# Will this change to a Trainium2 kernel pass its check?

The kernel runs 3 model parts in a row (vitl, musicgen, llama1b) on the 8 cores of one Trainium2 chip. It is written with Tile and Bass and kept as a source tree under src/, which a build step joins into one file. The check builds it, runs it in the instruction-level simulator with the race detector on, and compares the outputs with a reference. The source before the change passes.

## The change

~~~diff
--- a/src/common/consts.py
+++ b/src/common/consts.py
@@ -33,8 +33,10 @@
     for name in ("picks", "pick16", "odd", "own"):
         t = v.memset(c[name][:], 0.0)
     t.then_inc(s.dve, 1)
-    v.wait_ge(s.dve, n.dve + 2)
-    v.wait_ge(s.gp, n.gp + 2)
+    return n._replace(gp=n.gp + 3, dve=n.dve + 2)
+def build_picks(k, n):
+    nc, c, s = k.nc, k.sb, k.s
+    v = nc.vector
     with nc.allow_low_precision("sums of one 1 and zeros"):
         for i in range(NT):
             v.reduce_sum(c["picks"][:, i, J * i : J * i + J], c["ident"][:].rearrange("p (r j) -> p j r", j=J), axis=AX.X)
@@ -43,5 +45,5 @@
         src = c["ident"][:, 64 * h : 64 * h + 32].rearrange("p (i j o) -> p i j o", i=2, o=2)[:, :, :, 1]
         t = v.tensor_copy(c["odd"][:, h, :16].rearrange("p (i j) -> p i j", j=8), src)
     t.then_inc(s.dve, 1)
-    return n._replace(gp=n.gp + 3, dve=n.dve + 3)
+    return n._replace(dve=n.dve + 1)
 
--- a/src/common/mlp.py
+++ b/src/common/mlp.py
@@ -5,7 +5,7 @@
 DOWN = (7, 1, 2, 3, 4, 5)
 def up(k, n, w, first, parts, piece, leave):
     nc, sb, s = k.nc, k.sb, k.s
-    warm.idle(k, 14)
+    warm.idle(k, 8)
     nc.tensor.wait_ge(s.dve, n.dve)
     for a in range(2):
         slot = (piece + a) % AG_SLOTS
@@ -26,17 +26,24 @@
     nc, sb, s = k.nc, k.sb, k.s
     for load in range(first, first + parts):
         nc.tensor.wait_ge(s.load[load % RING], 16 * (load // RING + 1))
-    nc.tensor.wait_ge(*hidden)
     if tell:
         nc.gpsimd.wait_ge(s.pe, n.pe)
         exchange.tell(k, s.ag_free, release=[sb[f"ag{piece_in % AG_SLOTS}"][:], sb[f"ag{(piece_in + 1) % AG_SLOTS}"][:]])
         n = n._replace(tx=n.tx + 1)
+    def product(i, h, m):
+        return nc.tensor.matmul(k.ps[:, DOWN[2 * i + h], :], lhsT=sb["hid"][:, m, 128 * i : 128 * i + 128], rhs=sb[w][:, m, HALF * h : HALF * h + HALF], start=m == 0, stop=m == 3)
+    for h in range(2):
+        for m in range(3):
+            if h == 0:
+                nc.tensor.wait_ge(*hidden(m))
+            product(0, h, m)
+    nc.tensor.wait_ge(*hidden(3))
     for i in range(NT):
         for h in range(2):
+            for m in range(3 if i == 0 else 0, 4):
+                t = product(i, h, m)
+            t.then_inc(s.pe, 1)
             bank = k.ps[:, DOWN[2 * i + h], :]
-            for m in range(4):
-                t = nc.tensor.matmul(bank, lhsT=sb["hid"][:, m, 128 * i : 128 * i + 128], rhs=sb[w][:, m, HALF * h : HALF * h + HALF], start=m == 0, stop=m == 3)
-            t.then_inc(s.pe, 1)
             engine, copy, sem = (nc.vector, nc.vector.tensor_copy, s.dve) if h == 0 else (nc.scalar, nc.scalar.copy, s.act)
             engine.wait_ge(s.pe, n.pe + 2 * i + h + 1)
             copy(sb["part"][:, i, HALF * h : HALF * h + HALF], bank).then_inc(sem, 1)
@@ -47,7 +54,7 @@
             nc.gpsimd.wait_ge(s.rs_free, 16 * ((piece + i) // RS_SLOTS))
         exchange.scatter(k, sb[f"rs{slot}"][:], sb["part"][:, i, :], s.rs[slot], "R (S j) c -> S (R j) c")
     nc.tensor.wait_ge(s.dve, n.dve + 1)
-    warm.idle(k, 12)
+    warm.idle(k, 6)
     return n._replace(pe=n.pe + 6, act=n.act + 3, dve=n.dve + 3, tx=n.tx + 3)
 def collect(k, n, piece, tell):
     nc, sb, s = k.nc, k.sb, k.s
--- a/src/common/norm_rows.py
+++ b/src/common/norm_rows.py
@@ -29,7 +29,7 @@
     nc.gpsimd.tensor_tensor(mv[low, 3:4], mv[low, 2:3], sb["neghalf"][low, :], ALU.pow).then_inc(s.gp, 1)
     for a in range(2):
         nc.tensor.matmul(k.ps[:, 1 + a, 0:256], lhsT=shift, rhs=sb["sel8"][:, 2 * a : 2 * a + 2, :, :].rearrange("q k n l -> q (k n l)"), start=True, stop=False)
-    warm.idle(k, 9)
+    warm.idle(k, 6)
     nc.tensor.wait_ge(s.dve, n.dve + 7)
     for a in range(2):
         for b in range(2):
--- a/src/common/qkv.py
+++ b/src/common/qkv.py
@@ -1,6 +1,6 @@
 from src.common.sems import RING
 from src.common.shapes import ACT, ALU, KT, T, natural
-def run(k, n, w, first, rhs, order, when, bias=None):
+def run(k, n, w, first, rhs, order, when, banks, bias=None):
     nc, sb, s = k.nc, k.sb, k.s
     for j, name in enumerate(w):
         nc.tensor.wait_ge(s.load[(first + j) % RING], 16 * ((first + j) // RING + 1))
@@ -8,7 +8,7 @@
             if j == 0:
                 for sem, value in when.get(kk, ()):
                     nc.tensor.wait_ge(sem, value)
-            src, acc = rhs(kk), k.ps[:, 4 + j, :T]
+            src, acc = rhs(kk), k.ps[:, banks[j], :T]
             if len(src.shape) > 2:
                 acc = natural(acc)
             t = nc.tensor.matmul(acc, lhsT=sb[name][:, kk, :], rhs=src, start=a == 0, stop=a == KT - 1)
@@ -23,10 +23,10 @@
     nc.scalar.wait_ge(s.pe, n.pe + 1)
     for h in range(2):
         H = slice(64 * h, 64 * h + 64)
-        leave("act", sb["q2"][H, h, :], k.ps[H, 4, :T], 0, H).then_inc(s.act, 1)
+        leave("act", sb["q2"][H, h, :], k.ps[H, banks[0], :T], 0, H).then_inc(s.act, 1)
     nc.vector.wait_ge(s.pe, n.pe + 2)
-    leave("dve", sb["kT"][:], k.ps[:, 5, :T], 1, slice(0, 128)).then_inc(s.dve, 1)
+    leave("dve", sb["kT"][:], k.ps[:, banks[1], :T], 1, slice(0, 128)).then_inc(s.dve, 1)
     nc.scalar.wait_ge(s.pe, n.pe + 3)
-    leave("act", sb["vT"][:], k.ps[:, 6, :T], 2, slice(0, 128)).then_inc(s.act, 1)
+    leave("act", sb["vT"][:], k.ps[:, banks[2], :T], 2, slice(0, 128)).then_inc(s.act, 1)
     return n._replace(pe=n.pe + 3, act=n.act + 3, dve=n.dve + 1)
 
--- a/src/llama1b/config.py
+++ b/src/llama1b/config.py
@@ -1,5 +1,5 @@
 EPS = 1e-6
-GATE, UP, DOWN = 28, 32, 36
+GATE, UP, DOWN = 36, 44, 52
 VEC = 4
 SLOTS, OUT = 128, 96
 CHUNKS = 4
--- a/src/llama1b/down.py
+++ b/src/llama1b/down.py
@@ -9,7 +9,7 @@
     slot = lambda c: sb[f"rs{cfg.REDUCE + c // 2}"][:, HALF * (c % 2) : HALF * (c % 2) + HALF]
     for c in range(cfg.CHUNKS):
         nc.tensor.matmul(k.ps[32 * c : 32 * c + 32, 0, :], lhsT=sb["odd"][:, c % 2, :], rhs=sb["y1"][:], start=True, stop=False)
-    for load in range(cfg.DOWN, cfg.DOWN + 4):
+    for load in range(cfg.DOWN, cfg.DOWN + 8):
         nc.tensor.wait_ge(s.load[load % RING], 16 * (load // RING + 1))
     nc.tensor.wait_ge(s.dve, n.dve)
     for c in range(cfg.CHUNKS):
--- a/src/llama1b/gate_up.py
+++ b/src/llama1b/gate_up.py
@@ -9,27 +9,25 @@
         engine.wait_ge(s.dve, n.dve)
         engine.tensor_tensor(sb[f"lh{half}"][:], sb["lhall"][:], g, ALU.mult).then_inc(sem, 1)
     slots = lambda t: t.rearrange("p r (i j) -> p i r j", i=2)
-    for m in range(8):
-        for up in range(2):
-            acc = k.ps[:, 3 + 2 * (m % 2) + up, 0:128]
-            if m == 0:
-                for load in range(cfg.UP if up else cfg.GATE, (cfg.UP if up else cfg.GATE) + 4):
+    acc = lambda up, m: k.ps[:, 3 + 2 * up + m % 2, 128 * (m // 2) : 128 * (m // 2) + 128]
+    for up, (w, first) in enumerate((("l_wgate", cfg.GATE), ("l_wup", cfg.UP))):
+        for m in range(8):
+            if m >= 2:
+                nc.tensor.wait_ge(*((s.dve, n.dve + m) if up else (s.act, n.act + m - 1)))
+            for kk in range(16):
+                if m == 0 and kk % 2 == 0:
+                    load = first + kk // 2
                     nc.tensor.wait_ge(s.load[load % RING], 16 * (load // RING + 1))
-            if m >= 2 and not up:
-                nc.tensor.wait_ge(s.dve, n.dve + m)
-            for kk in range(16):
                 if m == 0 and not up and kk % 8 == 0:
                     nc.tensor.wait_ge(*((s.gp, n.gp + 1) if kk else (s.dve, n.dve + 1)))
-                t = nc.tensor.matmul(acc.rearrange("p (i r j) -> p i r j", i=2, r=8), lhsT=sb["l_wup" if up else "l_wgate"][:, kk, 128 * m : 128 * m + 128],
+                t = nc.tensor.matmul(acc(up, m).rearrange("p (i r j) -> p i r j", i=2, r=8), lhsT=sb[w][:, kk, 128 * m : 128 * m + 128],
                                      rhs=slots(sb[f"lh{kk // 8}"][:, :, kk % 8, :]), start=kk == 0, stop=kk == 15)
             t.then_inc(s.pe, 1)
-        gate, up_acc = (k.ps[:, 3 + 2 * (m % 2) + up, 0:128] for up in range(2))
-        nc.scalar.wait_ge(s.pe, n.pe + 2 * m + 1)
-        if m >= 2:
-            nc.scalar.wait_ge(s.dve, n.dve + m)
-        nc.scalar.activation(sb["sl"][:, m % 2, :], gate, ACT.Silu).then_inc(s.act, 1)
-        nc.vector.wait_ge(s.pe, n.pe + 2 * m + 2)
+    for m in range(8):
+        nc.scalar.wait_ge(s.pe, n.pe + m + 1)
+        nc.scalar.activation(sb["sl"][:, m, :], acc(0, m), ACT.Silu).then_inc(s.act, 1)
+        nc.vector.wait_ge(s.pe, n.pe + 8 + m + 1)
         nc.vector.wait_ge(s.act, n.act + m + 1)
-        nc.vector.tensor_tensor(sb["hidT"][:, m, :], up_acc, sb["sl"][:, m % 2, :], ALU.mult).then_inc(s.dve, 1)
+        nc.vector.tensor_tensor(sb["hidT"][:, m, :], acc(1, m), sb["sl"][:, m, :], ALU.mult).then_inc(s.dve, 1)
     return n._replace(pe=n.pe + 16, act=n.act + 8, dve=n.dve + 9, gp=n.gp + 1)
 
--- a/src/llama1b/norm.py
+++ b/src/llama1b/norm.py
@@ -30,7 +30,7 @@
     v.tensor_copy(mv[up, 3:4], mv[low, 3:4]).then_inc(s.dve, 1)
     v.wait_ge(s.dve, n.dve + 6)
     v.tensor_scalar(sb["scale"][:, 0:32].rearrange("p (h t) -> p h t", h=2), sb["odd"][:, :, :16], mv[:, 3:4], None, ALU.mult).then_inc(s.dve, 1)
-    warm.idle(k, 10)
+    warm.idle(k, 6)
     nc.tensor.wait_ge(s.dve, n.dve + 7)
     for q in range(4):
         t = nc.tensor.matmul(k.ps[:, 1, 32 * q : 32 * q + 32], lhsT=y1[:, 128 * q : 128 * q + 128], rhs=sb["scale"][:, 0:32], start=True, stop=True)
--- a/src/llama1b/plan.py
+++ b/src/llama1b/plan.py
@@ -7,14 +7,14 @@
     "l_wgate": ([128, 16, 1024], BF, 0), "l_wup": ([128, 16, 1024], BF, 32 * KB), "l_wdn": ([128, 8, 2048], BF, 64 * KB)}
 FRONT, FRONT_END = arena.stack(plan.LAYERS, [
     ("lh", [128, KT, 16], BF), ("lhall", [128, CORES, KT, 16], BF), ("lh0", [128, CORES, KT, 16], BF), ("lh1", [128, CORES, KT, 16], BF),
-    ("sl", [128, 2, 128], BF), ("hidT", [128, 8, 128], BF), ("fin", [128, HALF], BF)])
+    ("sl", [128, 8, 128], BF), ("hidT", [128, 8, 128], BF), ("fin", [128, HALF], BF)])
 BACK, BACK_END = arena.stack(plan.TABLE["q2"][2], [("lpart", [128, 2048], BF), *((f"y2_{c}", [128, HALF], BF) for c in range(cfg.CHUNKS))])
 assert BACK_END <= plan.TABLE["rec"][2]
 GAIN, END = arena.stack(plan.LAYERS + 21 * KB, [("gv", [16, 128], BF), ("gcol", [128, 16], FP)])
 TABLE = WEIGHTS | FRONT | BACK | GAIN
 def loads(k):
     rows = ((cfg.GATE, "l_wgate", "gate"), (cfg.UP, "l_wup", "up"), (cfg.DOWN, "l_wdn", "down"))
-    return [x for at, name, c in rows for x in parts(at, k.sb[name][:], tiles(k.io["llama1b_w_" + c]), 4)]
+    return [x for at, name, c in rows for x in parts(at, k.sb[name][:], tiles(k.io["llama1b_w_" + c]), 8)]
 def vectors(k):
     return [(k.sb["gv"][:], k.io["llama1b_g_m"].rearrange("(k p) -> k p", p=128))]
 
--- a/src/musicgen/attention.py
+++ b/src/musicgen/attention.py
@@ -4,8 +4,8 @@
 from src.musicgen import config as cfg
 def run(k, n):
     s, sb = k.s, k.sb
-    warm.idle(k, 14)
-    n = qkv.run(k, n, ("m_wq", "m_wk", "m_wv"), cfg.WQ, lambda kk: tile(k, cfg.GATHER_IN, kk), PIECE_TILES[0] + PIECE_TILES[1], arrivals(k, cfg.GATHER_IN))
+    warm.idle(k, 8)
+    n = qkv.run(k, n, ("m_wq", "m_wk", "m_wv"), cfg.WQ, lambda kk: tile(k, cfg.GATHER_IN, kk), PIECE_TILES[0] + PIECE_TILES[1], arrivals(k, cfg.GATHER_IN), (4, 5, 6))
     n = attend.run(k, n, causal=True)
     k.nc.gpsimd.wait_ge(s.dve, n.dve)
     exchange.scatter(k, sb["mixall1"][:, :384].rearrange("p (r l) -> p r l", r=8), sb["mixT"][:], s.mix[1], "R p S t -> S p R t")
--- a/src/musicgen/config.py
+++ b/src/musicgen/config.py
@@ -1,7 +1,7 @@
 EPS = 1e-5
 MK = 6
-MEM, WCK, WCV = 8, 9, 10
-WQ, WO, WCQ, WCO, WUP, WDN = 15, 18, 20, 22, 24, 26
+MEM, WCK, WCV = 10, 11, 12
+WQ, WO, WCQ, WCO, WUP, WDN = 17, 20, 24, 28, 32, 34
 VEC = 3
 GATHER_IN, GATHER_MLP, REDUCE = 2, 4, 3
 
--- a/src/musicgen/cross.py
+++ b/src/musicgen/cross.py
@@ -7,7 +7,7 @@
     nc, sb, s = k.nc, k.sb, k.s
     nc.tensor.wait_ge(s.act, n.act - 1)
     nc.tensor.wait_ge(s.dve, n.dve - 1)
-    for load in (cfg.WCQ, cfg.WCQ + 1):
+    for load in range(cfg.WCQ, cfg.WCQ + 4):
         nc.tensor.wait_ge(s.load[load % RING], 16 * (load // RING + 1))
     for r in range(CORES):
         for a, kk in enumerate(ORDER):
--- a/src/musicgen/mlp.py
+++ b/src/musicgen/mlp.py
@@ -8,7 +8,7 @@
         nc.scalar.wait_ge(s.pe, n.pe + m + 1)
         nc.scalar.activation(sb["hid"][:, m, :], k.ps[:, 3 + m, :T], ACT.Gelu_apprx_tanh).then_inc(s.act, 1)
     n = mlp.up(k, n, "m_wup", cfg.WUP, 2, cfg.GATHER_MLP, leave)._replace(act=n.act + 4)
-    n = mlp.down(k, n, "m_wdn", cfg.WDN, 2, cfg.REDUCE, (s.act, n.act), piece_in=cfg.GATHER_MLP, tell=False)
+    n = mlp.down(k, n, "m_wdn", cfg.WDN, 2, cfg.REDUCE, lambda m: (s.act, n.act - 3 + m), piece_in=cfg.GATHER_MLP, tell=False)
     nc.scalar.preload_act_table(ACT.Silu)
     return n
 
--- a/src/musicgen/plan.py
+++ b/src/musicgen/plan.py
@@ -22,9 +22,9 @@
             Load(cfg.WCK, sb["m_wck"][:], tiles(io["musicgen_w_ck"])), Load(cfg.WCV, sb["m_wcv"][:], tiles(io["musicgen_w_cv"]))]
 def loads(k):
     sb, io = k.sb, k.io
-    two = lambda at, c: parts(at, sb["m_w" + c][:], tiles(io["musicgen_w_" + {"up": "up", "dn": "down"}.get(c, c)]), 2)
+    some = lambda at, c, count: parts(at, sb["m_w" + c][:], tiles(io["musicgen_w_" + {"dn": "down"}.get(c, c)]), count)
     out = [Load(cfg.WQ + j, sb["m_w" + c][:], tiles(io["musicgen_w_" + c])) for j, c in enumerate("qkv")]
-    return out + two(cfg.WO, "o") + two(cfg.WCQ, "cq") + two(cfg.WCO, "co") + two(cfg.WUP, "up") + two(cfg.WDN, "dn")
+    return out + some(cfg.WO, "o", 4) + some(cfg.WCQ, "cq", 4) + some(cfg.WCO, "co", 4) + some(cfg.WUP, "up", 2) + some(cfg.WDN, "dn", 2)
 def vectors(k):
     io, sb, out = k.io, k.sb, []
     for i, c in enumerate("acm"):
--- a/src/musicgen/project.py
+++ b/src/musicgen/project.py
@@ -4,7 +4,7 @@
     nc, s, sb = k.nc, k.s, k.sb
     rows.residual(k, ["y0"])
     nc.tensor.wait_ge(s.mix[1], 16)
-    n = rows.project(k, n, "mixall1", "m_wo", cfg.WO, 2)
+    n = rows.project(k, n, "mixall1", "m_wo", cfg.WO, 4)
     src = k.ps[:, rows.BANK, :]
     n = norm_rows.run(k, n, src, (s.pe, n.pe), cfg.EPS, sb["gain2"][:], sb["shift2"][:], sb["mine0"])
     nc.scalar.wait_ge(s.dve, n.dve - 3)
--- a/src/musicgen/project_cross.py
+++ b/src/musicgen/project_cross.py
@@ -5,7 +5,7 @@
     nc, s, sb = k.nc, k.s, k.sb
     rows.residual(k, ["hi", "lo"])
     nc.tensor.wait_ge(s.dve, n.dve)
-    n = rows.project(k, n, "cmix", "m_wco", cfg.WCO, 2)
+    n = rows.project(k, n, "cmix", "m_wco", cfg.WCO, 4)
     src = k.ps[:, rows.BANK, :]
     n = norm_rows.run(k, n, src, (s.pe, n.pe), cfg.EPS, sb["gain3"][:], sb["shift3"][:], sb["mine1"])
     n = send(k, n, "mine1", cfg.GATHER_MLP)
--- a/src/schedule.py
+++ b/src/schedule.py
@@ -17,28 +17,28 @@
     nc, s = k.nc, k.s
     with section(k, "vitl", s.done[0]):
         nc.scalar.preload_act_table_set(EXP_LN)
-        stream.issue(k, w[0:8])
+        stream.issue(k, w[0:10])
         stream.vectors(k, nc.scalar, v_cfg.VEC_IN, v_plan.vectors_in(k))
         n = consts.build(k, n)
         nc.scalar.wait_ge(s.dve, 2)
         stream.vectors(k, nc.scalar, v_cfg.VEC_OWN, own_rows(k))
         stream.vectors(k, nc.scalar, v_cfg.VEC_MID, v_plan.vectors_mid(k))
         nc.tensor.wait_ge(s.dve, 1)
-        warm.idle(k, 24)
+        warm.idle(k, 16)
         n = v_norm.run(k, n)
         nc.gpsimd.wait_ge(s.pe, n.pe)
         exchange.tell(k, s.entered, release=[k.sb["x"][:], k.sb["xn"][:]])
         n = n._replace(tx=1)
-        stream.issue(k, w[8:15], after=[(s.pe, n.pe)])
+        stream.issue(k, w[10:20], after=[(s.pe, n.pe)])
         n = v_attention.run(k, n)
         n = m_source.run(k, n)
-        warm.idle(k, 8)
-        stream.issue(k, w[15:19], after=[(s.mix[0], 16)])
+        warm.idle(k, 4)
+        stream.issue(k, w[20:22], after=[(s.mix[0], 16)])
         stream.vectors(k, nc.sync, m_cfg.VEC, m_plan.vectors(k))
         n = v_project.run(k, n)
-        stream.issue(k, w[19:21], after=[(s.ag[1], 16)])
+        stream.issue(k, w[22:25], after=[(s.ag[1], 16)])
         n = v_mlp.run(k, n)
-        stream.issue(k, w[21:22], after=[(s.rs[2], 16)])
+        stream.issue(k, w[25:26], after=[(s.rs[2], 16)])
         n = v_out.run(k, n)
         close(k, n)
     return n
@@ -46,20 +46,21 @@
     nc, s = k.nc, k.s
     with section(k, "musicgen", s.done[1], [(s.stored[0], "y0all")]):
         n = m_norm.run(k, n)
+        nc.gpsimd.wait_ge(s.ag[3], 16)
         n = outputs.send(k, n, "y0", "y0all", s.rows[0])
-        stream.issue(k, w[22:28], after=[(s.ag[3], 16)])
+        stream.issue(k, w[26:32], after=[(s.ag[3], 16)])
         n = m_attention.run(k, n)
-        warm.idle(k, 10)
+        warm.idle(k, 5)
         nc.gpsimd.wait_ge(s.rows[0], 96)
         nc.gpsimd.nop().then_inc(s.stored[0], 1)
-        stream.issue(k, w[28:33], after=[(s.mix[1], 16)])
+        stream.issue(k, w[32:44], after=[(s.mix[1], 16)])
         n = m_project.run(k, n)
         n = m_cross.queries(k, n)
         n = m_cross.run(k, n)
         n = m_project_cross.run(k, n)
-        stream.issue(k, w[33:35], after=[(s.ag[1], 32)])
+        stream.issue(k, w[44:48], after=[(s.ag[1], 32)])
         n = m_mlp.run(k, n)
-        stream.issue(k, w[35:36], after=[(s.rs[1], 32)])
+        stream.issue(k, w[48:49], after=[(s.rs[1], 32)])
         stream.vectors(k, nc.sync, l_cfg.VEC, l_plan.vectors(k))
         n = m_out.run(k, n)
         close(k, n)
@@ -70,9 +71,10 @@
     with section(k, "llama1b", s.done[2], [(s.stored[1], "y1all")] + [(s.stored[2 + c], f"y2_{c}") for c in chunks]):
         n = l_norm.run(k, n)
         n = l_norm.gain(k, n)
+        nc.gpsimd.wait_ge(s.lh, 16)
         n = outputs.send(k, n, "y1", "y1all", s.rows[1])
-        stream.issue(k, w[36:40], after=[(s.lh, 16)])
-        warm.idle(k, 12)
+        stream.issue(k, w[49:60], after=[(s.lh, 16)])
+        warm.idle(k, 6)
         n = l_gate_up.run(k, n)
         nc.gpsimd.wait_ge(s.rows[1], 96)
         nc.gpsimd.nop().then_inc(s.stored[1], 1)
--- a/src/vitl/attention.py
+++ b/src/vitl/attention.py
@@ -1,10 +1,12 @@
-from src.common import attend, exchange, qkv
+from src.common import attend, consts, exchange, qkv
 from src.common.shapes import ALU, KT
 from src.vitl import config as cfg
+from src.vitl.norm_in import LEAVE, count
 def run(k, n):
     s, sb = k.s, k.sb
-    when = {kk: [(s.act, n.act - 3 + kk // 2)] if kk % 2 == 0 else [(s.dve, n.dve - 3 + kk // 2)] for kk in range(KT)}
-    n = qkv.run(k, n, ("v_wq", "v_wk", "v_wv"), cfg.WQ, lambda kk: sb["hT"][:, kk, :], range(KT), when, bias=sb["vcol"][:, 16:19])
+    when = {kk: [(s.act, n.act - 3 + count(kk, 0)) if e == 0 else (s.dve, n.dve - 5 + count(kk, 1))] for kk, e in enumerate(LEAVE)}
+    n = qkv.run(k, n, ("v_wq", "v_wk", "v_wv"), cfg.WQ, lambda kk: sb["hT"][:, kk, :], range(KT), when, (0, 1, 2), bias=sb["vcol"][:, 16:19])
+    n = consts.build_picks(k, n)
     n = attend.run(k, n, causal=False)
     k.nc.gpsimd.wait_ge(s.dve, n.dve)
     k.nc.gpsimd.wait_ge(s.entered, 16)
--- a/src/vitl/config.py
+++ b/src/vitl/config.py
@@ -1,5 +1,5 @@
 EPS = 1e-5
-X, WQ, WO, WUP, WDN = 0, 3, 6, 11, 13
+X, WQ, WO, WUP, WDN = 0, 3, 6, 13, 15
 VEC_IN, VEC_OWN, VEC_MID = 0, 1, 2
 SIGMOID = 1.702
 
--- a/src/vitl/mlp.py
+++ b/src/vitl/mlp.py
@@ -14,7 +14,7 @@
         nc.vector.wait_ge(s.act, n.act + m + 1)
         nc.vector.scalar_tensor_tensor(hid[:, m, :], bank, vcol[:, 19 + m : 20 + m], sig[:, m % 2, :], ALU.add, ALU.mult).then_inc(s.dve, 1)
     n = mlp.up(k, n, "v_wup", cfg.WUP, 2, 0, leave)._replace(act=n.act + 4, dve=n.dve + 4)
-    n = mlp.down(k, n, "v_wdn", cfg.WDN, 2, 0, (s.dve, n.dve), piece_in=0, tell=True)
+    n = mlp.down(k, n, "v_wdn", cfg.WDN, 2, 0, lambda m: (s.dve, n.dve - 3 + m), piece_in=0, tell=True)
     nc.scalar.preload_act_table_set("natural_log_exp_and_others")
     return n
 
--- a/src/vitl/norm_in.py
+++ b/src/vitl/norm_in.py
@@ -1,44 +1,51 @@
-from src.common.shapes import ACT, ALU, KT, NT, narrow
+from src.common.shapes import ACT, ALU, D, KT, NT
 from src.vitl import config as cfg
-NORMED = (8, 12, 13)
-def turned(k, kk):
-    bank, at = kk % 2 + 2 * (kk // 4), 384 * (kk // 2 % 2)
-    return narrow(k, bank)[:, at : at + 384]
+LEAVE = (0, 1, 1, 0, 1, 1, 0, 1)
+def count(k, engine):
+    return sum(e == engine for e in LEAVE[: k + 1])
 def run(k, n):
     nc, sb, s = k.nc, k.sb, k.s
     x, xn, st, mv, vcol = (sb[c] for c in ("x", "xn", "st_in", "mv_in", "vcol"))
     ident = sb["ident"]
-    def norm(i):
-        nc.vector.wait_ge(s.gp, n.gp + i + 1)
-        nc.vector.tensor_scalar(xn[:, i, :], x[:, i, :], mv[:, i, 0:1], mv[:, i, 3:4], ALU.subtract, ALU.mult).then_inc(s.dve, 1)
-    for i in range(NT):
-        nc.vector.wait_ge(s.load[cfg.X + i], 16)
-        nc.vector.bn_stats(st[:, i, 0:6], x[:, i, 0:512])
-        nc.vector.bn_stats(st[:, i, 6:12], x[:, i, 512:1024]).then_inc(s.dve, 1)
-        nc.vector.wait_ge(s.dve, n.dve + 4 * i + 1)
-        nc.vector.bn_aggr(mv[:, i, 0:2], st[:, i, :]).then_inc(s.dve, 1)
-        nc.vector.wait_ge(s.dve, n.dve + 4 * i + 2)
-        nc.vector.tensor_scalar(mv[:, i, 2:3], mv[:, i, 1:2], cfg.EPS, None, ALU.add).then_inc(s.dve, 1)
-        nc.gpsimd.wait_ge(s.dve, n.dve + 4 * i + 3)
-        nc.gpsimd.tensor_tensor(mv[:, i, 3:4], mv[:, i, 2:3], sb["neghalf"][:], ALU.pow).then_inc(s.gp, 1)
-        if i == 0:
-            nc.vector.wait_ge(s.pe, n.pe + 1)
-            nc.vector.tensor_copy(vcol[:, 0:23], narrow(k, 4)[:, 0:23]).then_inc(s.dve, 1)
-        else:
-            norm(i - 1)
-    norm(NT - 1)
+    v, a, g = nc.vector, nc.scalar, nc.gpsimd
+    a.wait_ge(s.load[cfg.X + 2], 16)
+    a.activation(xn[:, 2, :], x[:, 2, :], ACT.Identity, scale=-1.0 / D, accum_out=mv[:, 2, 0:1]).then_inc(s.act, 1)
+    a.wait_ge(s.act, n.act + 1)
+    a.activation(xn[:, 2, :], x[:, 2, :], ACT.Square, bias=mv[:, 2, 0:1], accum_out=mv[:, 2, 1:2]).then_inc(s.act, 1)
+    g.wait_ge(s.act, n.act + 2)
+    g.tensor_scalar(mv[:, 2, 2:3], mv[:, 2, 1:2], 1.0 / D, cfg.EPS, ALU.mult, ALU.add).then_inc(s.gp, 1)
+    g.wait_ge(s.gp, n.gp + 1)
+    g.tensor_tensor(mv[:, 2, 3:4], mv[:, 2, 2:3], sb["neghalf"][:], ALU.pow).then_inc(s.gp, 1)
+    for i in range(2):
+        v.wait_ge(s.load[cfg.X + i], 16)
+        v.bn_stats(st[:, i, 0:6], x[:, i, 0:512])
+        v.bn_stats(st[:, i, 6:12], x[:, i, 512:1024]).then_inc(s.dve, 1)
+        v.wait_ge(s.dve, n.dve + 2 * i + 1)
+        v.bn_aggr(mv[:, i, 0:2], st[:, i, :]).then_inc(s.dve, 1)
+        g.wait_ge(s.dve, n.dve + 2 * i + 2)
+        g.tensor_scalar(mv[:, i, 2:3], mv[:, i, 1:2], cfg.EPS, None, ALU.add).then_inc(s.gp, 1)
+        g.wait_ge(s.gp, n.gp + 2 * i + 3)
+        g.tensor_tensor(mv[:, i, 3:4], mv[:, i, 2:3], sb["neghalf"][:], ALU.pow).then_inc(s.gp, 1)
+    v.wait_ge(s.pe, n.pe + 1)
+    v.tensor_copy(vcol[:, 0:23], k.ps[:, 7, 384:407]).then_inc(s.dve, 1)
+    for at, i, op in ((2, 2, ALU.add), (4, 0, ALU.subtract), (6, 1, ALU.subtract)):
+        v.wait_ge(s.gp, n.gp + at)
+        v.tensor_scalar(xn[:, i, :], x[:, i, :], mv[:, i, 0:1], mv[:, i, 3:4], op, ALU.mult).then_inc(s.dve, 1)
     nc.tensor.wait_ge(s.gp, n.gp - 1)
     nc.tensor.wait_ge(s.vec[cfg.VEC_IN], 16 * 6)
-    nc.tensor.transpose(narrow(k, 4)[:, 0:23], sb["vp"][:], ident[:23, :23]).then_inc(s.pe, 1)
-    for i in range(NT):
-        nc.tensor.wait_ge(s.dve, n.dve + NORMED[i])
+    nc.tensor.matmul(k.ps[:, 7, 384:407], lhsT=sb["vp"][:], rhs=ident[:23, :23], start=True, stop=True).then_inc(s.pe, 1)
+    for a_, i in enumerate((2, 0, 1)):
+        nc.tensor.wait_ge(s.dve, n.dve + 6 + a_)
         for kk in range(KT):
-            t = nc.tensor.transpose(turned(k, kk)[:, 128 * i : 128 * i + 128], xn[:, i, 128 * kk : 128 * kk + 128], ident[:])
+            t = nc.tensor.matmul(k.ps[:, kk, 128 * i : 128 * i + 128], lhsT=xn[:, i, 128 * kk : 128 * kk + 128], rhs=ident[:], start=True, stop=True)
         t.then_inc(s.pe, 1)
-    nc.scalar.wait_ge(s.pe, n.pe + 4)
-    nc.vector.wait_ge(s.pe, n.pe + 4)
-    for kk in range(0, KT, 2):
-        nc.scalar.activation(sb["hT"][:, kk, :], turned(k, kk), ACT.Identity, bias=vcol[:, 8 + kk : 9 + kk], scale=vcol[:, kk : kk + 1]).then_inc(s.act, 1)
-        nc.vector.tensor_scalar(sb["hT"][:, kk + 1, :], turned(k, kk + 1), vcol[:, kk + 1 : kk + 2], vcol[:, 9 + kk : 10 + kk], ALU.mult, ALU.add).then_inc(s.dve, 1)
-    return n._replace(pe=n.pe + 4, act=n.act + 4, dve=n.dve + 17, gp=n.gp + 3)
+    a.wait_ge(s.pe, n.pe + 4)
+    v.wait_ge(s.pe, n.pe + 4)
+    for kk, engine in enumerate(LEAVE):
+        gain, bias, src = vcol[:, kk : kk + 1], vcol[:, 8 + kk : 9 + kk], k.ps[:, kk, 0:384]
+        if engine == 0:
+            a.activation(sb["hT"][:, kk, :], src, ACT.Identity, bias=bias, scale=gain).then_inc(s.act, 1)
+        else:
+            v.tensor_scalar(sb["hT"][:, kk, :], src, gain, bias, ALU.mult, ALU.add).then_inc(s.dve, 1)
+    return n._replace(pe=n.pe + 4, act=n.act + 5, dve=n.dve + 13, gp=n.gp + 6)
 
--- a/src/vitl/plan.py
+++ b/src/vitl/plan.py
@@ -19,7 +19,7 @@
     sb, io = k.sb, k.io
     out = [Load(cfg.X + i, sb["x"][:, i, :], io["vitl_x"][128 * i : 128 * i + 128, :]) for i in range(NT)]
     out += [Load(cfg.WQ + j, sb["v_w" + c][:], tiles(io["vitl_w_" + c])) for j, c in enumerate("qkv")]
-    return out + parts(cfg.WO, sb["v_wo"][:], tiles(io["vitl_w_o"]), 2)
+    return out + parts(cfg.WO, sb["v_wo"][:], tiles(io["vitl_w_o"]), 4)
 def loads_mlp(k):
     sb, io = k.sb, k.io
     return parts(cfg.WUP, sb["v_wup"][:], tiles(io["vitl_w_up"]), 2) + parts(cfg.WDN, sb["v_wdn"][:], tiles(io["vitl_w_down"]), 2)
--- a/src/vitl/project.py
+++ b/src/vitl/project.py
@@ -7,7 +7,7 @@
     nc.tensor.wait_ge(s.vec[cfg.VEC_MID], 16 * 5)
     rows.residual(k, ["own"], "v_bo")
     nc.tensor.wait_ge(s.mix[0], 16)
-    n = rows.project(k, n, "mixall0", "v_wo", cfg.WO, 2)
+    n = rows.project(k, n, "mixall0", "v_wo", cfg.WO, 4)
     src = k.ps[:, rows.BANK, :]
     n = norm_rows.run(k, n, src, (s.pe, n.pe), cfg.EPS, sb["gain0"][:], sb["shift0"][:], sb["mine0"])
     n = send(k, n, "mine0", 0)
~~~

## Review

The question for src/common/consts.py is which counters consts.build raises, on which engine, and what the two removed waits guarded.

~~~text
$ cat -n src/common/consts.py | sed -n '1,46p'
1	from src.common import arena
2	from src.common.arena import BF, FP
3	from src.common.shapes import ALU, AX, J, NT
4	NEG = -(2.0 ** 100)
5	TABLE, _END = arena.stack(arena.CONSTS, [
6	    ("ident", [128, 128], BF), ("mask_qk", [128, 128], BF), ("mask_kq", [128, 128], BF), ("ones", [128, 64], BF),
7	    ("picks", [128, NT, 64], BF), ("half2", [2, 2, 64], BF), ("sel8", [8, 4, 2, 64], BF), ("minus3", [3, 3, 128], BF),
8	    ("minus8", [8, 8, 128], BF), ("pick16", [128, 32], BF), ("odd", [128, 2, 32], BF), ("neghalf", [128, 1], FP), ("zeros", [128, 512], BF)])
9	assert _END <= arena.STATE
10	def diagonal(nc, t, pattern, value):
11	    nc.gpsimd.affine_select(t, t, pattern, ALU.not_equal, value, base=0, channel_multiplier=1)
12	def build(k, n):
13	    nc, c, s = k.nc, k.sb, k.s
14	    g = nc.gpsimd
15	    g.memset(c["ident"][:], 0.0)
16	    for name in ("half2", "minus3", "mask_qk", "mask_kq", "sel8", "minus8", "q2"):
17	        g.memset(c[name][:], 0.0)
18	    g.memset(c["neghalf"][:], -0.5).then_inc(s.gp, 1)
19	    g.wait_ge(s.gp, n.gp + 1)
20	    g.affine_select(c["ident"][:], c["ident"][:], [[-1, 128]], ALU.not_equal, 1.0, base=0, channel_multiplier=1).then_inc(s.gp, 1)
21	    diagonal(nc, c["minus3"][:], [[-1, 3], [0, 128]], -1.0)
22	    diagonal(nc, c["half2"][:], [[-1, 2], [0, 64]], 1.0)
23	    diagonal(nc, c["minus8"][:], [[-1, 8], [0, 128]], -1.0)
24	    diagonal(nc, c["sel8"][:], [[-1, 4], [-4, 2], [0, 64]], 1.0)
25	    for q, name in ((1, "mask_qk"), (-1, "mask_kq")):
26	        t = g.affine_select(c[name][:], c[name][:], [[-q, 128]], ALU.is_ge, NEG, base=0, channel_multiplier=q)
27	    t.then_inc(s.gp, 1)
28	    v = nc.vector
29	    v.memset(c["zeros"][:], 0.0).then_inc(s.dve, 1)
30	    v.memset(c["ones"][:], 1.0)
31	    for name in ("mixall0", "mixall1"):
32	        v.memset(c[name][:, 384:], 0.0)
33	    for name in ("picks", "pick16", "odd", "own"):
34	        t = v.memset(c[name][:], 0.0)
35	    t.then_inc(s.dve, 1)
36	    v.wait_ge(s.dve, n.dve + 2)
37	    v.wait_ge(s.gp, n.gp + 2)
38	    with nc.allow_low_precision("sums of one 1 and zeros"):
39	        for i in range(NT):
40	            v.reduce_sum(c["picks"][:, i, J * i : J * i + J], c["ident"][:].rearrange("p (r j) -> p j r", j=J), axis=AX.X)
41	        v.reduce_sum(c["pick16"][:, :16].rearrange("p (i j) -> p i j", j=8), c["ident"][:].rearrange("p (i r j) -> p i j r", i=2, j=8), axis=AX.X)
42	    for h in range(2):
43	        src = c["ident"][:, 64 * h : 64 * h + 32].rearrange("p (i j o) -> p i j o", i=2, o=2)[:, :, :, 1]
44	        t = v.tensor_copy(c["odd"][:, h, :16].rearrange("p (i j) -> p i j", j=8), src)
45	    t.then_inc(s.dve, 1)
46	    return n._replace(gp=n.gp + 3, dve=n.dve + 3)
~~~

The change inserts consts.build_picks between qkv and attend in vitl. The question is which counts attend waits for, and in which order.

~~~text
$ cat -n src/common/attend.py | sed -n '1,80p'
1	from src.common.shapes import ACT, ALU, AX, NT, T, by_token, narrow, natural
2	KEYED = ((6, 0, 1), (2, 3, 4))
3	SCALE = 0.125
4	def run(k, n, causal):
5	    nc, sb, s = k.nc, k.sb, k.s
6	    q2, kT, p, v, top, topT = (sb[c] for c in ("q2", "kT", "p", "v", "top", "topT"))
7	    lo = lambda b: 128 * b if causal else 0
8	    def scores(h, i):
9	        w = 128 * (i + 1) if causal else T
10	        bank = k.ps[:, 3 * h + i, :]
11	        t = nc.tensor.matmul(bank[:, :w], lhsT=q2[:, h, 128 * i : 128 * i + 128], rhs=kT[:, :w], start=True, stop=not causal)
12	        if causal:
13	            t = nc.tensor.matmul(bank[:, 128 * i : w], lhsT=sb["ident"][:], rhs=sb["mask_qk"][:], start=False, stop=True)
14	        t.then_inc(s.pe, 1)
15	    def keyed(h, b):
16	        bank = k.ps[:, KEYED[h][b], :]
17	        nc.tensor.matmul(bank[:, lo(b) : T], lhsT=kT[:, 128 * b : 128 * b + 128], rhs=q2[:, h, lo(b) :], start=True, stop=False)
18	        if causal:
19	            nc.tensor.matmul(bank[:, lo(b) : lo(b) + 128], lhsT=sb["ident"][:], rhs=sb["mask_kq"][:], start=False, stop=False)
20	    def fold(h, b):
21	        bank = k.ps[:, KEYED[h][b], :]
22	        for i in range(lo(b) // 128, NT):
23	            t = nc.tensor.matmul(bank[:, 128 * i : 128 * i + 128], lhsT=sb["minus3"][:, i, :], rhs=topT[:, h, :], start=False, stop=i == NT - 1)
24	        t.then_inc(s.pe, 1)
25	    def turn_top(h):
26	        nc.tensor.transpose(narrow(k, 7)[0:3, 512 + 128 * h : 640 + 128 * h], top[:, h, 0:3], sb["ident"][:]).then_inc(s.pe, 1)
27	    def weigh(h):
28	        H = slice(64 * h, 64 * h + 64)
29	        for b in range(NT):
30	            nc.tensor.wait_ge(s.act, n.act + 2 + 3 * h + b)
31	            nc.tensor.matmul(k.ps[H, 5, lo(b) : T], lhsT=v[:, b, H], rhs=p[:, h, b, lo(b) :], start=b == 0, stop=b == NT - 1)
32	            t = nc.tensor.matmul(k.ps[H, 6, lo(b) : T], lhsT=sb["ones"][:], rhs=p[:, h, b, lo(b) :], start=b == 0, stop=b == NT - 1)
33	        return t
34	    nc.tensor.wait_ge(s.act, n.act - 1)
35	    nc.tensor.wait_ge(s.dve, n.dve)
36	    for h in range(2):
37	        for i in range(NT):
38	            scores(h, i)
39	    nc.tensor.wait_ge(s.act, n.act)
40	    for i in range(NT):
41	        t = nc.tensor.transpose(narrow(k, 7)[:, 128 * i : 128 * i + 128], sb["vT"][:, 128 * i : 128 * i + 128], sb["ident"][:])
42	    t.then_inc(s.pe, 1)
43	    for b in range(NT):
44	        if b:
45	            nc.tensor.wait_ge(s.dve, n.dve + b)
46	        keyed(0, b)
47	    nc.tensor.wait_ge(s.dve, n.dve + 3)
48	    nc.tensor.wait_ge(s.act, n.act + 1)
49	    turn_top(0)
50	    keyed(1, 0)
51	    nc.tensor.wait_ge(s.dve, n.dve + 5)
52	    for b in range(NT):
53	        fold(0, b)
54	    keyed(1, 1)
55	    nc.tensor.wait_ge(s.dve, n.dve + 6)
56	    keyed(1, 2)
57	    nc.tensor.wait_ge(s.dve, n.dve + 7)
58	    turn_top(1)
59	    nc.tensor.wait_ge(s.dve, n.dve + 8)
60	    for b in range(NT):
61	        fold(1, b)
62	    weigh(0)
63	    weigh(1).then_inc(s.pe, 1)
64	    def maxima(h, i):
65	        w = 128 * (i + 1) if causal else T
66	        nc.vector.wait_ge(s.pe, n.pe + 3 * h + i + 1)
67	        nc.vector.reduce_max(top[:, h, i : i + 1], k.ps[:, 3 * h + i, :w], axis=AX.X).then_inc(s.dve, 1)
68	    def topT_out(h):
69	        nc.vector.wait_ge(s.pe, n.pe + 8 + 4 * h)
70	        nc.vector.tensor_copy(topT[:, h, :], narrow(k, 7)[0:3, 512 + 128 * h : 640 + 128 * h]).then_inc(s.dve, 1)
71	    for i in range(NT):
72	        maxima(0, i)
73	    maxima(1, 0)
74	    topT_out(0)
75	    maxima(1, 1)
76	    maxima(1, 2)
77	    topT_out(1)
78	    nc.vector.wait_ge(s.act, n.act + 9)
79	    nc.vector.tensor_tensor(by_token(sb["mixT"][:]), natural(k.ps[:, 5, :T]), natural(sb["rec"][:]), ALU.mult).then_inc(s.dve, 1)
80	    nc.scalar.wait_ge(s.pe, n.pe + 7)
~~~

The change alters the banks in src/common/qkv.py. The question is which order the PE matmuls and the copies have and which counters they raise.

~~~text
$ cat -n src/common/qkv.py | sed -n '1,31p'
1	from src.common.sems import RING
2	from src.common.shapes import ACT, ALU, KT, T, natural
3	def run(k, n, w, first, rhs, order, when, bias=None):
4	    nc, sb, s = k.nc, k.sb, k.s
5	    for j, name in enumerate(w):
6	        nc.tensor.wait_ge(s.load[(first + j) % RING], 16 * ((first + j) // RING + 1))
7	        for a, kk in enumerate(order):
8	            if j == 0:
9	                for sem, value in when.get(kk, ()):
10	                    nc.tensor.wait_ge(sem, value)
11	            src, acc = rhs(kk), k.ps[:, 4 + j, :T]
12	            if len(src.shape) > 2:
13	                acc = natural(acc)
14	            t = nc.tensor.matmul(acc, lhsT=sb[name][:, kk, :], rhs=src, start=a == 0, stop=a == KT - 1)
15	        t.then_inc(s.pe, 1)
16	    def leave(engine, dst, src, j, rows):
17	        if bias is None:
18	            return nc.scalar.copy(dst, src) if engine == "act" else nc.vector.tensor_copy(dst, src)
19	        b = bias[rows, j : j + 1]
20	        if engine == "act":
21	            return nc.scalar.activation(dst, src, ACT.Identity, bias=b)
22	        return nc.vector.tensor_scalar(dst, src, b, None, ALU.add)
23	    nc.scalar.wait_ge(s.pe, n.pe + 1)
24	    for h in range(2):
25	        H = slice(64 * h, 64 * h + 64)
26	        leave("act", sb["q2"][H, h, :], k.ps[H, 4, :T], 0, H).then_inc(s.act, 1)
27	    nc.vector.wait_ge(s.pe, n.pe + 2)
28	    leave("dve", sb["kT"][:], k.ps[:, 5, :T], 1, slice(0, 128)).then_inc(s.dve, 1)
29	    nc.scalar.wait_ge(s.pe, n.pe + 3)
30	    leave("act", sb["vT"][:], k.ps[:, 6, :T], 2, slice(0, 128)).then_inc(s.act, 1)
31	    return n._replace(pe=n.pe + 3, act=n.act + 3, dve=n.dve + 1)
~~~

In src/common/attend.py line 11 scores writes banks 0 to 5 after waits for act n.act - 1 and dve n.dve only, while qkv would now leave V in bank 2 for the scalar copy that raises n.act: a read without its wait. Other hazards to close are the new gpsimd waits, the load counts, and the gate and up accumulators. The question is how the race detector orders accesses in PSUM.

~~~text
$ grep -rnE '[Rr]ace.?detect|happens.before|vector clock|race condition|data race' docs
(library or docs, not printed)
~~~

Consts, attend and qkv showed counters pe, act, dve and gp counted by hand. The question for src/llama1b/gate_up.py is which counts the two old loops used, to compare with n.act + m - 1 and n.dve + m in the new loops.

~~~text
$ cat -n src/llama1b/gate_up.py | sed -n '1,34p'
1	from src.common.sems import RING
2	from src.common.shapes import ACT, ALU, CORES, KT
3	from src.llama1b import config as cfg
4	def run(k, n):
5	    nc, sb, s = k.nc, k.sb, k.s
6	    for half, (engine, sem) in enumerate(((nc.vector, s.dve), (nc.gpsimd, s.gp))):
7	        engine.wait_ge(s.lh, 16)
8	        g = sb["gcol"][:, 8 * half : 8 * half + 8].unsqueeze(1).unsqueeze(3).broadcast_to([128, CORES, KT, 16])
9	        engine.wait_ge(s.dve, n.dve)
10	        engine.tensor_tensor(sb[f"lh{half}"][:], sb["lhall"][:], g, ALU.mult).then_inc(sem, 1)
11	    slots = lambda t: t.rearrange("p r (i j) -> p i r j", i=2)
12	    for m in range(8):
13	        for up in range(2):
14	            acc = k.ps[:, 3 + 2 * (m % 2) + up, 0:128]
15	            if m == 0:
16	                for load in range(cfg.UP if up else cfg.GATE, (cfg.UP if up else cfg.GATE) + 4):
17	                    nc.tensor.wait_ge(s.load[load % RING], 16 * (load // RING + 1))
18	            if m >= 2 and not up:
19	                nc.tensor.wait_ge(s.dve, n.dve + m)
20	            for kk in range(16):
21	                if m == 0 and not up and kk % 8 == 0:
22	                    nc.tensor.wait_ge(*((s.gp, n.gp + 1) if kk else (s.dve, n.dve + 1)))
23	                t = nc.tensor.matmul(acc.rearrange("p (i r j) -> p i r j", i=2, r=8), lhsT=sb["l_wup" if up else "l_wgate"][:, kk, 128 * m : 128 * m + 128],
24	                                     rhs=slots(sb[f"lh{kk // 8}"][:, :, kk % 8, :]), start=kk == 0, stop=kk == 15)
25	            t.then_inc(s.pe, 1)
26	        gate, up_acc = (k.ps[:, 3 + 2 * (m % 2) + up, 0:128] for up in range(2))
27	        nc.scalar.wait_ge(s.pe, n.pe + 2 * m + 1)
28	        if m >= 2:
29	            nc.scalar.wait_ge(s.dve, n.dve + m)
30	        nc.scalar.activation(sb["sl"][:, m % 2, :], gate, ACT.Silu).then_inc(s.act, 1)
31	        nc.vector.wait_ge(s.pe, n.pe + 2 * m + 2)
32	        nc.vector.wait_ge(s.act, n.act + m + 1)
33	        nc.vector.tensor_tensor(sb["hidT"][:, m, :], up_acc, sb["sl"][:, m % 2, :], ALU.mult).then_inc(s.dve, 1)
34	    return n._replace(pe=n.pe + 16, act=n.act + 8, dve=n.dve + 9, gp=n.gp + 1)
~~~

The change adds a gpsimd wait for s.lh before outputs.send in llama1b. The question is on which engine the llama1b norm sends lh and where, and whether that send stands ahead of the new wait.

~~~text
$ cat -n src/llama1b/norm.py | sed -n '1,42p'
1	from src.common import exchange, warm
2	from src.common.shapes import ALU
3	from src.llama1b import config as cfg
4	def gain(k, n):
5	    nc, sb, s = k.nc, k.sb, k.s
6	    nc.tensor.wait_ge(s.vec[cfg.VEC], 16)
7	    turned = k.ps[:, 2, :].bitcast(sb["gv"][:].dtype)[:, 0:16]
8	    nc.tensor.transpose(turned, sb["gv"][:], sb["ident"][:16, :16]).then_inc(s.pe, 1)
9	    nc.vector.wait_ge(s.pe, n.pe + 1)
10	    nc.vector.tensor_copy(sb["gcol"][:], turned).then_inc(s.dve, 1)
11	    return n._replace(pe=n.pe + 1, dve=n.dve + 1)
12	def run(k, n):
13	    nc, sb, s = k.nc, k.sb, k.s
14	    st, mv, y1 = sb["stats"], sb["mv"], sb["y1"]
15	    up, low = slice(64, 128), slice(0, 64)
16	    v = nc.vector
17	    v.wait_ge(s.act, n.act)
18	    v.bn_stats(st[:, 0:6], y1[:]).then_inc(s.dve, 1)
19	    v.wait_ge(s.dve, n.dve + 1)
20	    v.tensor_copy(st[low, 6:12], st[up, 0:6]).then_inc(s.dve, 1)
21	    v.wait_ge(s.dve, n.dve + 2)
22	    v.bn_aggr(mv[low, 0:2], st[low, :]).then_inc(s.dve, 1)
23	    v.wait_ge(s.dve, n.dve + 3)
24	    v.scalar_tensor_tensor(mv[low, 2:3], mv[low, 0:1], mv[low, 0:1], mv[low, 1:2], ALU.mult, ALU.add).then_inc(s.dve, 1)
25	    v.wait_ge(s.dve, n.dve + 4)
26	    v.tensor_scalar(mv[low, 4:5], mv[low, 2:3], cfg.EPS, None, ALU.add).then_inc(s.dve, 1)
27	    nc.gpsimd.wait_ge(s.dve, n.dve + 5)
28	    nc.gpsimd.tensor_tensor(mv[low, 3:4], mv[low, 4:5], sb["neghalf"][low, :], ALU.pow).then_inc(s.gp, 1)
29	    v.wait_ge(s.gp, n.gp + 1)
30	    v.tensor_copy(mv[up, 3:4], mv[low, 3:4]).then_inc(s.dve, 1)
31	    v.wait_ge(s.dve, n.dve + 6)
32	    v.tensor_scalar(sb["scale"][:, 0:32].rearrange("p (h t) -> p h t", h=2), sb["odd"][:, :, :16], mv[:, 3:4], None, ALU.mult).then_inc(s.dve, 1)
33	    warm.idle(k, 10)
34	    nc.tensor.wait_ge(s.dve, n.dve + 7)
35	    for q in range(4):
36	        t = nc.tensor.matmul(k.ps[:, 1, 32 * q : 32 * q + 32], lhsT=y1[:, 128 * q : 128 * q + 128], rhs=sb["scale"][:, 0:32], start=True, stop=True)
37	    t.then_inc(s.pe, 1)
38	    nc.scalar.wait_ge(s.pe, n.pe + 1)
39	    nc.scalar.copy(sb["lh"][:].rearrange("p (h q) t -> p q h t", h=2), k.ps[:, 1, 0:128].rearrange("p (q h t) -> p q h t", q=4, h=2)).then_inc(s.act, 1)
40	    nc.gpsimd.wait_ge(s.act, n.act + 1)
41	    exchange.gather(k, sb["lhall"][:].rearrange("p r k t -> p r (k t)"), sb["lh"][:].rearrange("p k t -> p (k t)"), s.lh, "R p f -> S p R f")
42	    return n._replace(pe=n.pe + 1, act=n.act + 1, dve=n.dve + 7, gp=n.gp + 1, tx=n.tx + 1)
~~~

The grep in docs pointed to docs/trainium-docs/memories/02-psum.md lines 189 and 206, on accesses of two engines to one bank. norm.py sends lh on line 41, ahead of the new gpsimd wait, and the increments behind the new gate_up counts stand in the diff. The question is what exactly that page says the detector reports for such a pair.

~~~text
$ cat -n docs/trainium-docs/memories/02-psum.md | sed -n '180,212p'
(library or docs, not printed)
~~~

The lines of attend.py up to 80 gave the PE and DVE order but not all scalar instructions. The question is whether the last lines of attend.py put any scalar wait that would order the vT copy before scores.

~~~text
$ cat -n src/common/attend.py | sed -n '78,90p'
78	    nc.vector.wait_ge(s.act, n.act + 9)
79	    nc.vector.tensor_tensor(by_token(sb["mixT"][:]), natural(k.ps[:, 5, :T]), natural(sb["rec"][:]), ALU.mult).then_inc(s.dve, 1)
80	    nc.scalar.wait_ge(s.pe, n.pe + 7)
81	    nc.scalar.copy(v[:], narrow(k, 7)[:, 0:T].rearrange("p (i e) -> p i e", i=NT)).then_inc(s.act, 1)
82	    for h in range(2):
83	        for b in range(NT):
84	            nc.scalar.wait_ge(s.pe, n.pe + 9 + 4 * h + b)
85	            nc.scalar.activation(p[:, h, b, lo(b) :], k.ps[:, KEYED[h][b], lo(b) : T], ACT.Exp, scale=SCALE).then_inc(s.act, 1)
86	    nc.scalar.wait_ge(s.pe, n.pe + 16)
87	    nc.scalar.activation(sb["rec"][:], k.ps[:, 6, :T], ACT.Ln).then_inc(s.act, 1)
88	    nc.scalar.wait_ge(s.act, n.act + 8)
89	    nc.scalar.activation(sb["rec"][:], sb["rec"][:], ACT.Exp, scale=-1.0).then_inc(s.act, 1)
90	    return n._replace(pe=n.pe + 16, act=n.act + 9, dve=n.dve + 9)
~~~

The question is how rows.project maps its count of loads to tiles of the weight, since WO and WCO now come in four parts.

~~~text
$ cat -n src/common/rows.py | sed -n '1,20p'
1	from src.common.sems import RING
2	from src.common.shapes import HALF, KT, OWN, half
3	BANK = 0
4	def residual(k, terms, bias=None):
5	    nc, sb = k.nc, k.sb
6	    for a, t in enumerate(terms):
7	        nc.tensor.matmul(k.ps[:, BANK, :], lhsT=sb["ident"][:], rhs=sb[t][:], start=a == 0, stop=False)
8	    if bias is not None:
9	        nc.tensor.matmul(k.ps[:, BANK, :], lhsT=sb["half2"][:].rearrange("q n l -> q (n l)"), rhs=sb[bias][:], start=False, stop=False)
10	def project(k, n, src, w, first, parts):
11	    nc, sb, s = k.nc, k.sb, k.s
12	    for kk in range(KT):
13	        if kk % (KT // parts) == 0:
14	            load = first + kk // (KT // parts)
15	            nc.tensor.wait_ge(s.load[load % RING], 16 * (load // RING + 1))
16	        for h in range(2):
17	            t = nc.tensor.matmul(k.ps[half(h), BANK, :], lhsT=sb[src][:, OWN * kk : OWN * kk + 64],
18	                                 rhs=sb[w][:, kk, HALF * h : HALF * h + HALF], start=False, stop=kk == KT - 1)
19	    t.then_inc(s.pe, 1)
20	    return n._replace(pe=n.pe + 1)
~~~

Line 206 of 02-psum.md answers that unordered accesses of two engines to one bank and quadrant are reported; attend.py lines 78 to 90 hold no wait that puts the vT copy before scores. rows.project divides KT tiles by its parts, so four loads fit WO and WCO. The question is where lib/ describes PsumBankConflict.

~~~text
$ grep -rnE 'PsumBankConflict|[Rr]ace[_ ]?[Dd]etect.*(order|clock|happens)|happens.before' lib/concourse
(library or docs, not printed)
~~~

The grep pointed to lib/concourse/race_detector.pyi line 44, where the bank conflict is a kind of race condition. The question is what the stub says about ordering.

~~~text
$ cat -n lib/concourse/race_detector.pyi | sed -n '1,80p'
(library or docs, not printed)
~~~

The stub says that two engines in one PSUM bank and quadrant with nothing ordering them are a race, reads included. That decides bank 2: scores(0, 2) on the tensor engine against the scalar copy into vT. The overwrite behaviour of accum_out stays open. What does the check report for the changed kernel?

## Verdict

1. The change moves the vitl Q, K and V sums from banks 4, 5, 6 to 0, 1, 2 (qkv.py line 11, vitl/attention.py).
2. attend.py lines 34 to 38: the tensor engine waits for act n.act - 1 and dve n.dve, then scores writes banks 3h + i, that is 0 to 5. The wait for act n.act stands after them, on line 39.
3. qkv.py lines 23 to 31: act n.act - 1 covers both q2 copies (bank 0), dve n.dve covers kT (bank 1). The vT copy is the increment to n.act, and it now reads bank 2. Before, V lay in bank 6, first rewritten by keyed(0, 0) after line 39. build_picks raises dve without waiting for act, so it orders nothing here.
4. scores(0, 2) therefore writes bank 2 unordered with the scalar read: a data race, which the detector names PsumBankConflict.
5. Closed: the norm's evacuation counts (act base + 2 + count, dve base + 8 + count); picks, as vector has met gp 5 and dve 3; the bank 7 vcol copy at dve base + 5 before the transposes at dve base + 6; the new gate_up loops in the diff, where from m = 2 on act n.act + m - 1 (gate) and dve n.dve + m (up) free each bank; lh, sent in norm.py line 41 ahead of the new gpsimd wait; four parts in rows.project.
6. Open: whether accum_out overwrites mv_in, and the ag[3] wait, whose send was not read. Both weigh less.

Forecast: data race.

## The check

~~~text
tile_stack_vitl_musicgen_llama1b.py: 40 modules, 1168 lines
E   concourse.bass_interp.WorkerRaceCondition: Worker process crashed during simulation: 1 (exit code 1), 2 (exit code 1), 3 (exit code 1), 4 (exit code 1), 5 (exit code 1), 6 (exit code 1), 7 (exit code 1), 8 (exit code 1)
E   Worker 1 raised bass_rust.PsumBankConflict: PSUM bank conflict (core 0): PE WRITE(banks) and the earlier Activation READ(banks) both use PSUM bank 2, partitions 0-31, and nothing orders them: the earlier instruction is Activation instruction #25 and engine PE is only synchronized with Activation instructions through #24. Two engines may not access one 2048-byte PSUM bank within the same 32-partition quadrant at the same time, reads included and whether or not their bytes overlap (here partitions 0-127 on Activation and 0-127 on PE): the bank is one single-ported RAM per partition and the hardware does not arbitrate. On trn2 the NEFF runs to completion and NRT reports TRAINIUM_NC_ERROR_TYPE_PSUM_COLLISION (NRT_EXEC_COMPLETED_WITH_ERR, code 1004), a colliding read can return corrupted data and a colliding Activation or DVE write is mostly dropped; measured for every pairing of a PE write, an Activation read or write and a DVE read or write in one block, clean across quadrants and across banks. Order the two with a semaphore wait, or put them on different banks. (neuron-cc's schedul
E   Prior Instruction I-432 : ACT Activation wait:S[pe]>=7 out=[dt.bfloat16@timed_kernel/vT_127_set:[[384, 128], [1, 384]]] in=[dt.float32@banks_set+1024:[[4096, 128], [1, 384]], dt.float32@timed_kernel/vcol_156_set+18:[[24, 128], [1, 1]], 1, 0] func=ActivationFunctionType.Identity  update:S[act]++1 layer=timed_kernel
E   Current Instruction I-443 :  PE Matmult out=[dt.float32@banks_set+1024:[[4096, 128], [1, 384]]] in=[dt.bfloat16@timed_kernel/kT_126_set:[[384, 128], [1, 384]], dt.bfloat16@timed_kernel/q2_125_set+256:[[768, 128], [1, 128]]] start_tensor_calc=True stop_tensor_calc=True tile_size=(128, 128) tile_position=(0, 0)  update:S[pe]++1 layer=timed_kernel
E   Prior READ AP: PhysicalAccessPattern(ap=[[4096, 128], [1, 384]], offset=1024, dtype=dt.float32, dynamic_ap_info=None, memref='banks', memsetref='banks_set', shape_register=None, bass_ap=None)
E   Current WRITE AP: PhysicalAccessPattern(ap=[[4096, 128], [1, 384]], offset=1024, dtype=dt.float32, dynamic_ap_info=None, memref='banks', memsetref='banks_set', shape_register=None, bass_ap=None)
E   Prior Instruction Traceback:
E     File "test_sim_stack_vitl_musicgen_llama1b.py", line 1161, in test_tile_stack_vitl_musicgen_llama1b
E       _rtest()
E     File "test_sim_stack_vitl_musicgen_llama1b.py", line 867, in test_tile_stack_vitl_musicgen_llama1b
E       _ret = tile_stack_vitl_musicgen_llama1b_kernel(tc, ins, outs)
E     File "src/main.py:20, in tile_stack_vitl_musicgen_llama1b_kernel
E       schedule__run(common_shapes__Kit(tc, nc, common_sems__allocate(tc), sb, arena.psum, io), common_shapes__Counts(), outs)
E     File "src/schedule.py:90, in schedule__run
E       n = schedule__vitl(k, n, w)
E     File "src/schedule.py:33, in schedule__vitl
E       n = vitl_attention__run(k, n)
E     File "src/vitl/attention.py:8, in vitl_attention__run
E       n = common_qkv__run(k, n, ("v_wq", "v_wk", "v_wv"), vitl_config__WQ, lambda kk: sb["hT"][:, kk, :], range(common_shapes__KT), when, (0, 1, 2), bias=sb["vcol"][:, 16:19])
E     File "src/common/qkv.py:30, in common_qkv__run
E       leave("act", sb["vT"][:], k.ps[:, banks[2], :common_shapes__T], 2, slice(0, 128)).then_inc(s.act, 1)
E     File "src/common/qkv.py:21, in leave
E       return nc.scalar.activation(dst, src, common_shapes__ACT.Identity, bias=b)
E   Current Instruction Traceback:
E     File "test_sim_stack_vitl_musicgen_llama1b.py", line 1161, in test_tile_stack_vitl_musicgen_llama1b
E       _rtest()
E     File "test_sim_stack_vitl_musicgen_llama1b.py", line 867, in test_tile_stack_vitl_musicgen_llama1b
E       _ret = tile_stack_vitl_musicgen_llama1b_kernel(tc, ins, outs)
E     File "src/main.py:20, in tile_stack_vitl_musicgen_llama1b_kernel
E       schedule__run(common_shapes__Kit(tc, nc, common_sems__allocate(tc), sb, arena.psum, io), common_shapes__Counts(), outs)
E     File "src/schedule.py:90, in schedule__run
E       n = schedule__vitl(k, n, w)
E     File "src/schedule.py:33, in schedule__vitl
E       n = vitl_attention__run(k, n)
E     File "src/vitl/attention.py:10, in vitl_attention__run
E       n = common_attend__run(k, n, causal=False)
E     File "src/common/attend.py:38, in common_attend__run
E       scores(h, i)
E     File "src/common/attend.py:11, in scores
E       t = nc.tensor.matmul(bank[:, :w], lhsT=q2[:, h, 128 * i : 128 * i + 128], rhs=kT[:, :w], start=True, stop=not causal)
E   (The other workers' errors are in this exception's `raised`, and on stderr.)
1 failed
~~~

## Finding the cause

The check reports a PSUM bank conflict in bank 2 between the scalar copy into vT and scores, as traced, with the scalar engine known only through its instruction 24. The question for this run is whether V in bank 6, with Q and K kept in banks 0 and 1, cures that report.

The message names the vT copy (qkv.py line 30, scalar instruction 25, reading PSUM bank 2) and the scores matmul (attend.py line 11, tensor engine, writing bank 2). attend.py line 34 waits for act n.act - 1, which covers the two q2 copies; the wait for act n.act, raised by the vT copy, stands on line 39 after all six scores, whose banks are 0 to 5. The argument (0, 1, 2) on line 8 of vitl/attention.py set it off: V formerly lay in bank 6, outside the scores. Bank 6 is first rewritten by keyed(0, 0), after line 39. In the new norm bank 6 is emptied by the scalar engine (LEAVE[6] is 0), and the tensor engine waits for that copy at kk = 6 of Q, before V starts.

~~~diff
--- a/src/vitl/attention.py
+++ b/src/vitl/attention.py
@@ -5,7 +5,7 @@
 def run(k, n):
     s, sb = k.s, k.sb
     when = {kk: [(s.act, n.act - 3 + count(kk, 0)) if e == 0 else (s.dve, n.dve - 5 + count(kk, 1))] for kk, e in enumerate(LEAVE)}
-    n = qkv.run(k, n, ("v_wq", "v_wk", "v_wv"), cfg.WQ, lambda kk: sb["hT"][:, kk, :], range(KT), when, (0, 1, 2), bias=sb["vcol"][:, 16:19])
+    n = qkv.run(k, n, ("v_wq", "v_wk", "v_wv"), cfg.WQ, lambda kk: sb["hT"][:, kk, :], range(KT), when, (0, 1, 6), bias=sb["vcol"][:, 16:19])
     n = consts.build_picks(k, n)
     n = attend.run(k, n, causal=False)
     k.nc.gpsimd.wait_ge(s.dve, n.dve)
~~~

The bank 2 conflict should disappear, since V sits in bank 6 until the tensor engine has waited for act n.act. The check likely passes; the points left open, such as accum_out into mv_in and the early ag[3] wait on gpsimd, are the likeliest places for another report.

~~~text
tile_stack_vitl_musicgen_llama1b.py: 40 modules, 1168 lines
Relative error of output 0 in the simulator: 3.888e-03
Relative error of output 1 in the simulator: 6.328e-03
Relative error of output 2 in the simulator: 7.626e-03
1 passed
~~~

## Why

The change passed banks (0, 1, 2) to qkv.run on line 8 of src/vitl/attention.py, so V was summed in PSUM bank 2. The scalar copy into vT (src/common/qkv.py line 30), whose increment brings s.act to n.act, read that bank. In src/common/attend.py, scores(0, 2) writes bank 2 after waits for act n.act - 1 (line 34) and dve n.dve (line 35); the wait for act n.act follows on line 39. The check raised PsumBankConflict on these two instructions. Replacing (0, 1, 2) by (0, 1, 6) was the single edit, and the check passed, which isolates the bank of V.

To carry away: V in bank 6, first rewritten in attend after the wait for act n.act, held; V in bank 2, rewritten by scores before that wait, failed.

Read before the verdict: src/common/consts.py:1-46, src/common/attend.py:1-80, src/common/qkv.py:1-31, src/llama1b/gate_up.py:1-34, src/llama1b/norm.py:1-42, docs/trainium-docs/memories/02-psum.md:180-212, src/common/attend.py:78-90, src/common/rows.py:1-20, lib/concourse/race_detector.pyi:1-80.
